# Will this change to a Trainium2 kernel pass its check?

The kernel runs 3 model parts in a row (pe, gru, lumina) on the 8 cores of one Trainium2 chip. It is written with Tile and Bass and kept as a source tree under src/, which a build step joins into one file. The check builds it, runs it in the instruction-level simulator with the race detector on, and compares the outputs with a reference. The source before the change passes.

## The change

~~~diff
--- a/src/pe/first.py
+++ b/src/pe/first.py
@@ -2,7 +2,7 @@
 from src.common.warm import warm
 from src.pe import attention, norm, project
 from src.pe.config import CHUNKS, TILES, by_block
-IDLE = {0: 6, 1: 4, 2: 4, 3: 4}
+IDLE = {0: 6, 1: 4}
 def blank(k, i):
     sb, j, h = k.sb, i // 2 % 2, i % 2
     cols = slice(640 * j, 640 * j + 640)
@@ -67,8 +67,8 @@
     f.stats(3)
     f.bias()
     f.scale(2)
+    f.gain()
     f.turn(2)
-    f.gain()
     f.scale(3)
     f.turn(3)
     f.more_gain()
@@ -78,7 +78,7 @@
     f.spread(0, 0, 1)
     f.stats(6)
     f.spread(0, 2, 3)
-    warm(k, project.BANK_SPARE, 3)
+    warm(k, project.BANK_SPARE, 6)
     f.ready(0)
     f.product(0, 1)
     f.turn(4)
--- a/src/pe/layer.py
+++ b/src/pe/layer.py
@@ -59,7 +59,7 @@
     own, read = own
     k.pe.after(k.dve, read)
     k.x.arrived(k.sp, "mix2")
-    k.stream.each(down_tail, 4, 1, [(k.pe, k.mod)])
+    k.stream.each(down_tail, 6, 2, [(k.pe, k.mod)])
     h2 = output.run(k, own.mark, lambda count: warm(k, banks.of("warm_wo"), count))
     tables.use(k, tables.GELU)
     mod.send(k, read, h2)
~~~

## Review

The diff touches src/pe/first.py in three places: the IDLE table, the order of f.gain and f.turn(2), and a warm count. What do IDLE, gain, turn and scale do?

~~~text
$ cat -n src/pe/first.py | sed -n '1,80p'
1	from src.common import banks, rope
2	from src.common.warm import warm
3	from src.pe import attention, norm, project
4	from src.pe.config import CHUNKS, TILES, by_block
5	IDLE = {0: 6, 1: 4, 2: 4, 3: 4}
6	def blank(k, i):
7	    sb, j, h = k.sb, i // 2 % 2, i % 2
8	    cols = slice(640 * j, 640 * j + 640)
9	    part, value = ((sb.pe_qa[64:128, h, cols], 0.0), (sb.pe_ka[64:128, h, cols], 1.0), (sb.pe_va[:, 5 * h : 5 * h + 5, 64:192], 1.0))[i // 4]
10	    k.pool.after(k.pool, k.pool.n)
11	    return k.pool.chain(k.nc.gpsimd.memset(part, value))
12	class First:
13	    def __init__(self, k, loads):
14	        self.k, self.loads, self.n, self.p = k, loads, norm.Norm(), project.Chunks()
15	        self.angles, self.fold, self.marks, self.tables = rope.Tables(k.sb.pe_angx, project.BANK_SPARE), project.Fold(), {}, {}
16	    def stats(self, *tiles):
17	        for t in tiles:
18	            norm.stats(self.k, self.n, t, self.loads.x[t])
19	            norm.rows(self.k, self.n, t)
20	            if t <= 5:
21	                self.blank(t + 2)
22	    def blank(self, *parts):
23	        for i in parts:
24	            self.p.blank = blank(self.k, i)
25	    def scale(self, t):
26	        norm.scale(self.k, self.n, t)
27	    def turn(self, t):
28	        norm.turn(self.k, self.n, t, banks.of("tile"), project.BANK_SPARE, IDLE.get(t, 0))
29	    def bias(self):
30	        project.fold_bias(self.k, self.fold, self.loads.qkv, self.loads.early)
31	    def gain(self):
32	        project.fold_gain(self.k, self.fold, self.loads.early)
33	    def more_gain(self):
34	        project.fold_more(self.k, self.fold)
35	    def ready(self, i):
36	        self.k.pe.after(self.k.act, self.fold.bias)
37	        self.k.pe.after(self.k.act, self.n.copied[min(4 * i + 3, TILES - 1)])
38	        for pair in self.fold.scaled:
39	            self.k.pe.after(*pair)
40	    def product(self, i, which):
41	        project.product(self.k, self.p, i, CHUNKS[i], which)
42	    def value_product(self, i, *tiles):
43	        self.marks[i] = project.value_product(self.k, self.p, i, CHUNKS[i], tiles)
44	    def values(self, i):
45	        project.values(self.k, self.p, i, CHUNKS[i], self.marks[i], self.fold.bias)
46	    def spread(self, i, *parts):
47	        sb, c = self.k.sb, CHUNKS[i]
48	        self.loads.angles.done(self.k.pool)
49	        jobs = [(sb.pe_angn[:, a, c[0] : c[0] + c[1]], by_block(out, c)) for a, out in enumerate((sb.pe_cosT, sb.pe_sinT))]
50	        self.make = self.angles.spread(self.k, jobs, parts)
51	    def table(self, i):
52	        self.tables[i] = self.make()
53	    def angled(self, i, which):
54	        project.angled(self.k, self.p, i, CHUNKS[i], self.tables[i], which)
55	    def summed(self, i, which, line=None, bank=None):
56	        project.summed(self.k, self.p, i, CHUNKS[i], which, line or self.k.act, bank)
57	def run(k, loads):
58	    f = First(k, loads)
59	    loads.consts.done(k.pe)
60	    f.blank(0, 1)
61	    f.stats(0, 1)
62	    f.scale(0)
63	    f.turn(0)
64	    f.stats(2)
65	    f.scale(1)
66	    f.turn(1)
67	    f.stats(3)
68	    f.bias()
69	    f.scale(2)
70	    f.turn(2)
71	    f.gain()
72	    f.scale(3)
73	    f.turn(3)
74	    f.more_gain()
75	    f.stats(4)
76	    f.stats(5)
77	    f.scale(4)
78	    f.spread(0, 0, 1)
79	    f.stats(6)
80	    f.spread(0, 2, 3)
~~~

The file shows that gain calls project.fold_gain, turn calls norm.turn with project.BANK_SPARE and an idle count, and rope.Tables also takes BANK_SPARE (lines 15, 28, 32). What scale and warm wait on is not shown there. Hazards to weigh: BANK_SPARE, shared by the warms and the angle tables, and an engine order changed by moving gain. In src/pe/project.py, named in that import, what do fold_gain, fold_bias and fold_more write, and with which waits?

~~~text
$ cat -n src/pe/project.py | sed -n '1,75p'
1	from src.common import banks, rope
2	from src.common.names import ACT, ALU, P
3	from src.pe.config import KC
4	BANK_Q, BANK_K, BANKS_TURN, BANK_V, BANK_SPARE = (banks.of(n) for n in ("q", "k", "pair", "v", "spare"))
5	BY_ACT, BY_DVE = range(2), (range(2, 4), range(4, KC))
6	class Fold:
7	    scaled, bias = [], 0
8	def fold_bias(k, f, weights, early):
9	    nc, sb = k.nc, k.sb
10	    weights.done(k.pe)
11	    early.done(k.pe)
12	    ps, pv = sb.bank(BANK_Q), sb.bank(BANK_K)[:, 0:P]
13	    for i in range(2):
14	        for c in range(KC):
15	            nc.tensor.matmul(ps[:, i : i + 1], lhsT=sb.w_qkv[:, i, c], rhs=sb.v_ba[:, c : c + 1], start=(c == 0), stop=False)
16	        inst = nc.tensor.matmul(ps[:, i : i + 1], lhsT=sb.v_bqkv[:, i], rhs=sb.k_ones[0:1, 0:1], start=False, stop=True)
17	    f.qk = k.pe.mark(inst)
18	    for c in range(KC):
19	        nc.tensor.matmul(pv, lhsT=sb.v_ba[:, c : c + 1].broadcast_to([P, P]), rhs=sb.w_qkv[:, 2, c], start=(c == 0), stop=False)
20	    f.v = k.pe.mark(nc.tensor.matmul(pv, lhsT=sb.k_ones[0:1, :], rhs=sb.v_bqkv[:, 2], start=False, stop=True))
21	    k.act.after(k.pe, f.v)
22	    f.bias = k.act.mark(nc.scalar.copy(sb.pe_cvb[:, :], pv))
23	def fold_gain(k, f, early):
24	    nc, sb = k.nc, k.sb
25	    early.done(k.dve)
26	    gains = k.dve.chain(nc.vector.tensor_copy(sb.v_gaf[:, :], sb.v_ga[:, :]))
27	    k.act.after(k.dve, gains)
28	    for c in BY_ACT:
29	        inst = nc.scalar.activation(out=sb.w_qkv[:, :, c], in_=sb.w_qkv[:, :, c], func=ACT.Copy, scale=sb.v_gaf[:, c : c + 1])
30	    f.scaled = [(k.act, k.act.mark(inst))]
31	    k.dve.after(k.pe, f.v)
32	    nc.vector.tensor_copy(sb.v_cqk[:, :], sb.bank(BANK_Q)[:, 0:2])
33	    fold_more(k, f, BY_DVE[0])
34	def fold_more(k, f, chunks=BY_DVE[1]):
35	    for c in chunks:
36	        inst = k.nc.vector.tensor_scalar_mul(k.sb.w_qkv[:, :, c], k.sb.w_qkv[:, :, c], k.sb.v_gaf[:, c : c + 1])
37	    f.scaled.append((k.dve, k.dve.mark(inst)))
38	class Chunks:
39	    def __init__(self):
40	        self.raw, self.angled, self.turns, self.values = {}, {}, {}, {}
41	def product(k, s, i, chunk, which):
42	    nc, sb = k.nc, k.sb
43	    _, _, t0, n, _, _ = chunk
44	    ps = sb.bank((BANK_Q, BANK_K)[which])[:, 0:n]
45	    k.pe.after(k.act, s.raw.get((i - 1, which)))
46	    for c in range(KC):
47	        inst = nc.tensor.matmul(ps, lhsT=sb.w_qkv[:, which, c], rhs=sb.pe_hT[:, c, t0 : t0 + n], start=(c == 0), stop=(c == KC - 1))
48	    k.act.after(k.pe, k.pe.mark(inst))
49	    k.act.after(k.dve, s.angled.get((i - 2, which)))
50	    s.raw[i, which] = k.act.mark(nc.scalar.activation(out=sb.pe_qb[:, i % 2, which, 0:n], in_=ps, func=ACT.Identity, bias=sb.v_cqk[:, which : which + 1], scale=1.0))
51	def value_product(k, s, i, chunk, tiles):
52	    nc, sb = k.nc, k.sb
53	    _, _, t0, n, _, _ = chunk
54	    ps = sb.bank(BANK_V)[:, 0:n]
55	    k.pe.after(k.dve, s.values.get(i - 1))
56	    for t in tiles:
57	        for c in range(KC):
58	            at = t0 + t * P
59	            inst = nc.tensor.matmul(ps[:, t * P : (t + 1) * P], lhsT=sb.pe_hT[:, c, at : at + P], rhs=sb.w_qkv[:, 2, c], start=(c == 0), stop=(c == KC - 1))
60	    return k.pe.mark(inst)
61	def angled(k, s, i, chunk, tables, which):
62	    sb = k.sb
63	    _, _, t0, n, _, _ = chunk
64	    cols, before = slice(t0, t0 + n), s.turns.get((i - 1, which))
65	    k.dve.after(k.act, tables)
66	    s.angled[i, which] = rope.products(
67	        k, sb.pe_qb[:, i % 2, which, 0:n], (k.act, s.raw[i, which]), sb.pe_cosT[:, cols], sb.pe_sinT[:, cols],
68	        sb.pe_t1[:, which, 0:n], sb.pe_t2[:, which, 0:n], before.turned if before else None,
69	    )
70	def summed(k, s, i, chunk, which, line, bank=None):
71	    sb = k.sb
72	    _, _, t0, n, _, _ = chunk
73	    cols, dst, before = slice(t0, t0 + n), (sb.pe_qa, sb.pe_ka)[which], s.turns.get((i - 1, which))
74	    if before:
75	        before.hold(k.pe)
~~~

fold_gain queues work on ACT and DVE and scales w_qkv in place; ACT waits for f.v, the mark of the last PE matmul of fold_bias, in fold_bias (lines 20-21), and for the DVE copy of the gains in fold_gain (line 27); DVE waits for f.v in fold_gain (line 31). Whether norm.turn depends on its place before the fold is open. The pe package's norm, imported in first.py line 3, decides it: what do scale and turn wait on, and what does the idle count do?

~~~text
$ cat -n src/pe/norm.py | sed -n '1,75p'
1	from src.common import consts
2	from src.common.warm import warm
3	from src.common.names import ALU
4	from src.pe.config import CHUNKS, EPS, KC
5	class Norm:
6	    def __init__(self):
7	        self.stats, self.roots, self.rows, self.turned, self.copied = {}, {}, {}, {}, {}
8	def stats(k, s, t, x_batch):
9	    nc, sb, slot = k.nc, k.sb, t % 3
10	    x = sb.pe_x[:, t]
11	    x_batch.done(k.dve)
12	    nc.vector.bn_stats(sb.v_st[:, slot, 0], x[:, 0:512])
13	    m = k.dve.mark(nc.vector.bn_stats(sb.v_st[:, slot, 1], x[:, 512:1024]))
14	    k.dve.after(k.dve, m)
15	    s.stats[t] = k.dve.mark(nc.vector.bn_aggr(sb.v_mv[:, slot], sb.v_st[:, slot].rearrange("p a b -> p (a b)")))
16	def rows(k, s, t):
17	    nc, sb, slot = k.nc, k.sb, t % 3
18	    rs = sb.v_rs[:, slot : slot + 1]
19	    k.pool.after(k.dve, s.stats[t])
20	    k.pool.chain(nc.gpsimd.tensor_scalar_add(rs, sb.v_mv[:, slot, 1:2], EPS))
21	    s.roots[t] = k.pool.mark(consts.inverse_root(k, rs, 1))
22	def scale(k, s, t):
23	    nc, sb, slot = k.nc, k.sb, t % 3
24	    k.dve.after(k.pool, s.roots[t])
25	    k.dve.after(k.dve, s.stats[t])
26	    k.dve.after(k.pe, s.turned.get(t - 4))
27	    s.rows[t] = k.dve.mark(
28	        nc.vector.tensor_scalar(out=sb.pe_hn[:, t % 4], in0=sb.pe_x[:, t], scalar1=sb.v_mv[:, slot, 0:1], scalar2=sb.v_rs[:, slot : slot + 1], op0=ALU.subtract, op1=ALU.mult)
29	    )
30	def turn(k, s, t, banks, spare, idle):
31	    nc, sb, bank = k.nc, k.sb, banks[t % 2]
32	    ps = sb.bank_bf(bank).rearrange("p (k t) -> p k t", k=KC)
33	    warm(k, spare, idle)
34	    k.pe.after(k.dve, s.rows[t])
35	    k.pe.after(k.act, s.copied.get(t - 2))
36	    for c in range(KC):
37	        inst = nc.tensor.transpose(ps[:, c], sb.pe_hn[:, t % 4, c:1024:KC], sb.k_ident[:, :])
38	    s.turned[t] = k.pe.mark(inst)
39	    first, blocks, at, n, _, _ = CHUNKS[min(t // 4, 2)]
40	    dst = sb.pe_hT[:, :, at : at + n].rearrange("p k (c i b) -> p k i c b", c=8, i=blocks)[:, :, t - first]
41	    k.act.after(k.pe, s.turned[t])
42	    s.copied[t] = k.act.mark(nc.scalar.copy(dst, ps.rearrange("p k (c b) -> p k c b", b=16)))
~~~

norm.turn writes a tile bank after s.rows and s.copied, and warm comes first on the spare bank (lines 33-38); scale waits on s.turned four tiles back (line 26). Open hazards: tile banks against BANK_Q, warm against a spare reader, and stream.each with 6 and 2 in layer.py. Where do each, down_tail, class Tables and the table behind banks.of stand?

~~~text
$ grep -rnE 'down_tail|def each|stream\.|def warm|\bwarm\(|class Tables|"spare"|def of\b|spare|class Stream|Stream\(' src
src/main.py:17:        self.stream, self.x = Stream(tc, self.sp), Exchange(tc, nc)
src/pe/first.py:81:    warm(k, project.BANK_SPARE, 3)
src/pe/norm.py:30:def turn(k, s, t, banks, spare, idle):
src/pe/norm.py:33:    warm(k, spare, idle)
src/pe/output.py:30:        k.stream.wait(k.pe, f"w_o{i}")
src/pe/output.py:76:    warm(3)
src/pe/output.py:78:    warm(5)
src/pe/layer.py:30:    up, (down, down_tail, down_last) = load.up_weights(k), load.down_weights(k)
src/pe/layer.py:32:        k.stream.push(key, out, in_)
src/pe/layer.py:46:            k.stream.push(key, out, in_)
src/pe/layer.py:47:        k.stream.each(down_last, 4, 8)
src/pe/layer.py:62:    k.stream.each(down_tail, 4, 1, [(k.pe, k.mod)])
src/pe/layer.py:63:    h2 = output.run(k, own.mark, lambda count: warm(k, banks.of("warm_wo"), count))
src/pe/mlp.py:16:            k.stream.wait(k.pe, f"w_up{j // 4}")
src/pe/mlp.py:47:                    k.stream.wait(k.pe, f"w_dn{j // 4}")
src/pe/mlp.py:56:    k.stream.wait(k.pe, "w_dn_last")
src/pe/project.py:4:BANK_Q, BANK_K, BANKS_TURN, BANK_V, BANK_SPARE = (banks.of(n) for n in ("q", "k", "pair", "v", "spare"))
src/gru/output.py:18:            k.stream.wait(k.pe, f"g_w_o{i}")
src/gru/layer.py:9:            k.stream.push(key, out, in_, [(k.pe, mark), (k.dve, k.x2_moved)])
src/gru/layer.py:27:        warm(k, banks.of("warm_gru"), 2)
src/gru/steps.py:38:        k.stream.wait(k.pe, f"g_w_back{i}")
src/gru/steps.py:68:        k.stream.wait(k.pe, f"g_w_in{i}")
src/schedule.py:49:        warm(k, banks.of("warm_wo2"), 2)
src/common/warm.py:1:def warm(k, bank, count):
src/common/banks.py:8:    ("spare", (7,), "start", "qkv", ()),
src/common/banks.py:66:def of(name):
src/common/stream.py:2:class Stream:
src/common/stream.py:21:    def each(self, loads, most, chunks, free=()):
src/common/rope.py:2:class Tables:
src/lumina/output.py:11:        k.stream.wait(k.pe, f"l_w_o{i}")
src/lumina/output.py:45:    warm(k, BANK_SPARE, 3)
src/lumina/layer.py:4:        k.stream.push(key, out, in_, [(k.pe, k.up_done[7])])
src/lumina/layer.py:7:        k.stream.pieces(key, pieces, [(k.pe, k.down_done)], 2)
src/lumina/mlp.py:11:        k.stream.wait(k.pe, key)
src/lumina/mlp.py:32:    k.stream.wait(k.pe, "l_down")
src/lumina/mlp.py:48:        warm(k, BANKS_DOWN[0], 1)
src/lumina/mod.py:21:        k.stream.wait(k.pe, f"l_mod{i}")
src/lumina/fold.py:13:            self.k.stream.wait(line, f"l_qkv{i}")
~~~

The listing puts class Stream and each in src/common/stream.py (lines 2 and 21), the spare bank at bank 7 in banks.py line 8, and down_tail in layer.py lines 30 and 62. Does each(loads, most, chunks, free) change the number of semaphores, the counts waited on or the queue order when 4, 1 become 6, 2?

~~~text
$ cat -n src/common/stream.py | sed -n '1,60p'
1	LANES = 6
2	class Stream:
3	    def __init__(self, tc, sp):
4	        self.sp = sp
5	        self.sems = [tc.alloc_semaphore(f"stream_{i}") for i in range(LANES)]
6	        self.count = 0
7	        self.at = {}
8	    def push(self, key, out, in_, free=(), most=LANES):
9	        i, lane = self.count, self.count % LANES
10	        if i >= most:
11	            self.arrived(self.sp, i - most)
12	        for line, mark in free:
13	            self.sp.after(line, mark)
14	        self.sp.e.dma_start(out=out, in_=in_).then_inc(self.sems[lane], 16)
15	        self.at[key] = i
16	        self.count += 1
17	    def pieces(self, key, parts, free=(), most=LANES):
18	        for i, (out, in_) in enumerate(parts):
19	            self.push((key, i), out, in_, free, most)
20	        self.at[key] = self.count - 1, len(parts)
21	    def each(self, loads, most, chunks, free=()):
22	        for key, out, in_ in loads:
23	            parts = [(out[:, i : i + chunks], in_[:, i : i + chunks]) for i in range(0, out.shape[1], chunks)]
24	            self.pieces(key, parts, free, most)
25	    def wait(self, line, key):
26	        last, count = self.at[key] if isinstance(self.at[key], tuple) else (self.at[key], 1)
27	        for i in range(max(last - count + 1, last - LANES + 1), last + 1):
28	            self.arrived(line, i)
29	    def arrived(self, line, i):
30	        lane, value = i % LANES, 16 * (i // LANES + 1)
31	        name = f"stream_{lane}"
32	        if line.seen.get(name, 0) < value:
33	            line.e.wait_ge(self.sems[lane], value)
34	            line.seen[name] = value
~~~

The grep before it also shows push in layer.py lines 32 and 46, each in lines 47 and 62, and the unpacking of down_tail in line 30. What is on the stream before line 62, and what does k.mod order there?

~~~text
$ cat -n src/pe/layer.py | sed -n '15,85p'
15	        self.x = [Batch(tc, f"x{t}") for t in range(TILES)]
16	def start(k):
17	    loads = Loads(k)
18	    load.x_and_weights(k, loads.x, loads.qkv)
19	    consts.load(k, loads.consts)
20	    tables.use(k, tables.GATES)
21	    vectors.load_early(k, loads.early)
22	    load.angles(k, loads.angles)
23	    k.pid = k.nc.partition_id()
24	    vectors.load_late(k, loads.late)
25	    return loads
26	def run(k):
27	    nc, sb = k.nc, k.sb
28	    loads = start(k)
29	    loads.x[TILES - 1].done(k.sp)
30	    up, (down, down_tail, down_last) = load.up_weights(k), load.down_weights(k)
31	    for key, out, in_ in (*load.output_weights(k), *up[:6]):
32	        k.stream.push(key, out, in_)
33	    projected, s = first.run(k, loads)
34	    k.pe.after(k.act, projected.tables)
35	    k.cols = vectors.turn(k, loads.late, project.BANK_SPARE)
36	    silu = mod.condition(k, (k.pool, k.cols))
37	    own = []
38	    def load_behind_projections():
39	        k.sp.after(k.pe, projected.last)
40	        k.sp.after(k.pe, projected.turns[2, 0].turned)
41	        k.sp.after(k.dve, projected.turns[2, 0].raw)
42	        k.pool.after(k.dve, projected.turns[2, 0].raw)
43	        k.sp.after(k.pool, k.pool.mark(nc.gpsimd.memset(sb.pe_xo[:, 1], 0.0)))
44	        load.own_rows(k, loads.own)
45	        for key, out, in_ in (*lumina_load.mod_weights(k), *up[6:], *down):
46	            k.stream.push(key, out, in_)
47	        k.stream.each(down_last, 4, 8)
48	    projected.late[2] = load_behind_projections
49	    def after_maxes():
50	        own.append(output.Own(k, loads.own, s.wide.read[s.wide.count - 1]))
51	        def column(j):
52	            k.pe.after(*s.narrow.read[s.narrow.count - 1])
53	            k.mod = mod.columns(k, silu, (j,))
54	        calls = [*(lambda j=j: column(j) for j in range(9)), lambda: own.append(mod.keep(k, k.mod))]
55	        for i, call in enumerate(own[0].calls()):
56	            calls.insert(2 * i, call)
57	        return calls
58	    attention.run(k, projected, s, after_maxes)
59	    own, read = own
60	    k.pe.after(k.dve, read)
61	    k.x.arrived(k.sp, "mix2")
62	    k.stream.each(down_tail, 4, 1, [(k.pe, k.mod)])
63	    h2 = output.run(k, own.mark, lambda count: warm(k, banks.of("warm_wo"), count))
64	    tables.use(k, tables.GELU)
65	    mod.send(k, read, h2)
66	    act, x2_mark = mlp.up(k, h2)
67	    tables.use(k, tables.GATES)
68	    for line in (k.act, k.dve):
69	        k.x.departed(line, k.x.so_far())
70	    gru_layer.prefetch(k, lumina_load.projection_weights(k))
71	    lumina_layer.prefetch_early(k)
72	    k.gains = mod.gains(k)
73	    entry = gru_layer.Entry(k, gru_layer.small_loads(k, [(k.pe, k.wo_done)]))
74	    angles = lumina_layer.Angles(k)
75	    y = mlp.down(k, act, x2_mark, entry.chunk)
76	    return y, entry, angles
~~~

stream.py lines 8-34: push i waits for load i-most, lanes are i modulo 6, and wait covers up to six last pieces; 6 waits on the same lane's previous load. layer.py line 62 keeps k.mod as a PE mark that SP waits for before each tail piece; later tail readers were not shown there. Next the spare bank: does rope.Tables, seen in first.py line 15, put unread data in it?

~~~text
$ cat -n src/common/rope.py | sed -n '1,45p'
1	from src.common.names import P
2	class Tables:
3	    def __init__(self, wide, bank):
4	        self.wide, self.bank, self.turned, self.copied = wide, bank, 0, 0
5	    def spread(self, k, jobs, parts=range(4)):
6	        nc, copies = k.nc, [(i, h) for i in range(len(jobs)) for h in range(2)]
7	        k.pool.after(k.pe, self.turned)
8	        for i, h in (copies[part] for part in parts):
9	            angles = jobs[i][0]
10	            n = angles.shape[1]
11	            src = angles.unsqueeze(3).broadcast_to([P, n, 32, 2])
12	            spread = k.pool.mark(nc.gpsimd.tensor_copy(self.wide[:, 4 * i : 4 * i + n, h], src))
13	        return lambda: self.turn(k, jobs, spread)
14	    def turn(self, k, jobs, spread):
15	        nc, sb = k.nc, k.sb
16	        k.pe.after(k.pool, spread)
17	        k.pe.after(k.act, self.copied)
18	        ps = sb.bank_bf(self.bank)
19	        for i, (angles, _) in enumerate(jobs):
20	            for t in range(angles.shape[1]):
21	                src = self.wide[:, 4 * i + t].rearrange("p h i two -> p (h i two)")
22	                inst = nc.tensor.transpose(ps[:, (4 * i + t) * P : (4 * i + t + 1) * P], src, sb.k_ident[:, :])
23	        self.turned = k.pe.mark(inst)
24	        k.act.after(k.pe, self.turned)
25	        for i, (angles, out) in enumerate(jobs):
26	            cols = ps[:, 4 * i * P : (4 * i + angles.shape[1]) * P]
27	            self.copied = k.act.mark(nc.scalar.copy(out, cols.rearrange("p (t c b) -> p t c b", c=8, b=16)))
28	        return self.copied
29	class Turn:
30	    def __init__(self, raw, turned, read):
31	        self.raw, self.turned, self.read = raw, turned, read
32	    def hold(self, line):
33	        for pair in self.read:
34	            line.after(*pair)
35	def products(k, raw, raw_mark, cos, sin, t1, t2, free):
36	    k.dve.after(*raw_mark)
37	    k.dve.after(k.pe, free)
38	    k.nc.vector.tensor_mul(t1, raw, cos)
39	    return k.dve.mark(k.nc.vector.tensor_mul(t2, raw, sin))
40	def add(k, mark, bank, n, t1, t2, outs):
41	    nc, sb = k.nc, k.sb
42	    ps = sb.bank(bank)[:, 0:n]
43	    k.pe.after(k.dve, mark)
44	    nc.tensor.matmul(ps, lhsT=sb.k_ident[:, :], rhs=t1, start=True, stop=False)
45	    turned = k.pe.mark(nc.tensor.matmul(ps, lhsT=sb.k_turn[:, :], rhs=t2, start=False, stop=True))
~~~

rope.py lines 14-28 show PE transposing tables into the spare bank and ACT copying them out, with PE waiting there for that copy at the next table turn (line 17). A warm between a turn and its copy would overwrite it. In the rest of First's run in src/pe/first.py, does table() precede line 81, and what turns come after it?

~~~text
$ cat -n src/pe/first.py | sed -n '78,135p'
78	    f.spread(0, 0, 1)
79	    f.stats(6)
80	    f.spread(0, 2, 3)
81	    warm(k, project.BANK_SPARE, 3)
82	    f.ready(0)
83	    f.product(0, 1)
84	    f.turn(4)
85	    f.product(0, 0)
86	    f.scale(5)
87	    f.turn(5)
88	    f.table(0)
89	    f.stats(7)
90	    f.spread(1, 0, 1)
91	    f.scale(6)
92	    f.turn(6)
93	    f.value_product(0, 0, 1)
94	    f.stats(8)
95	    f.spread(1, 2, 3)
96	    f.scale(7)
97	    f.turn(7)
98	    f.value_product(0, 2, 3)
99	    f.angled(0, 1)
100	    f.angled(0, 0)
101	    f.stats(9)
102	    f.scale(8)
103	    f.summed(0, 1)
104	    f.summed(0, 0, k.dve)
105	    f.table(1)
106	    f.spread(2, 0, 1, 2, 3)
107	    f.blank(8, 9)
108	    f.ready(1)
109	    f.product(1, 1)
110	    f.turn(8)
111	    f.scale(9)
112	    f.turn(9)
113	    f.angled(1, 1)
114	    f.product(1, 0)
115	    s = attention.begin(k, f.p, f.n)
116	    s.early(k, 2)
117	    f.summed(1, 1)
118	    f.table(2)
119	    f.ready(2)
120	    f.product(2, 1)
121	    f.angled(1, 0)
122	    s.early(k, 2)
123	    f.values(0)
124	    f.summed(1, 0)
125	    f.product(2, 0)
126	    f.angled(2, 1)
127	    s.early(k, 1)
128	    f.summed(2, 1)
129	    s.early(k, 1)
130	    f.value_product(1, 0, 1)
131	    s.early(k, 2)
132	    f.value_product(1, 2, 3)
133	    f.values(1)
134	    p = f.p
135	    k.norms, p.tables = f.n, f.tables[2]
~~~

rope.py shows the spare bank holding angle tables until ACT has copied them. banks.py line 8 puts spare at bank 7 and line 66 defines of. Which banks do tile, q and k take, so that fold_gain's DVE read of BANK_Q and the tile turn moved behind it do not share a bank?

~~~text
$ cat -n src/common/banks.py | sed -n '1,75p'
1	from src.common.stages import STAGES
2	ROWS = (
3	    ("tile", (0, 1), "start", "qkv", ()),
4	    ("q", (2,), "start", "qkv", ()),
5	    ("k", (3,), "start", "qkv", ()),
6	    ("pair", (4, 5), "start", "qkv", ()),
7	    ("v", (6,), "start", "qkv", ()),
8	    ("spare", (7,), "start", "qkv", ()),
9	    ("max", (0, 1, 2), "att", "att", ()),
10	    ("max_first", (1, 2, 3, 4), "att", "att", ("max",)),
11	    ("score", (3, 4, 5), "att", "att", ("max_first",)),
12	    ("out", (6, 7), "att", "att", ()),
13	    ("own", (1, 2), "att", "att", ("max", "max_first")),
14	    ("mod", (0,), "att", "att", ("max",)),
15	    ("wo", (0, 1, 2, 3), "wo", "wo", ()),
16	    ("norm_b", (0, 1), "wo", "wo", ("wo",)),
17	    ("wo_b", (6,), "wo", "wo", ()),
18	    ("norm", (4, 5), "wo", "wo", ()),
19	    ("warm_wo", (3,), "wo", "wo", ("wo",)),
20	    ("up", (0, 1, 2, 3, 6, 7, 4, 5), "up", "up", ()),
21	    ("down", (0, 1, 2, 3), "down", "down", ()),
22	    ("rows0", (4, 7), "gru_out", "gru_out", ()),
23	    ("gate_rx", (0, 1), "gru", "gru", ()),
24	    ("gate_z", (2, 3), "gru", "gru", ()),
25	    ("gate_h", (4,), "gru", "gru", ()),
26	    ("state", (5, 6), "down", "gru", ()),
27	    ("warm_gru", (7,), "gru", "gru", ()),
28	    ("shift", (7, 3), "gru", "gru", ("gate_z", "warm_gru")),
29	    ("angles", (1,), "gru", "gru", ("gate_rx",)),
30	    ("late", (1, 3), "gru", "gru_out", ("gate_rx", "gate_z", "shift", "angles")),
31	    ("norm_x", (0, 2), "gru_out", "l_in", ()),
32	    ("rows1_late", (5,), "gru_out", "l_in", ()),
33	    ("down_last", (5,), "l_in", "l_in", ("rows1_late",)),
34	    ("warm_in", (3,), "l_in", "l_in", ()),
35	    ("pack", (0, 1, 2), "l_qkv", "l_qkv", ()),
36	    ("mean", (3, 4), "l_qkv", "l_qkv", ()),
37	    ("l_v", (6, 7), "l_qkv", "l_qkv", ()),
38	    ("l_score", (0, 1, 2), "l_att", "l_att", ()),
39	    ("l_max", (3, 4, 5), "l_att", "l_att", ()),
40	    ("l_out", (3, 4, 5), "l_att", "l_att", ("l_max",)),
41	    ("l_row", (6, 7), "l_att", "l_att", ()),
42	    ("warm_att", (7,), "l_att", "l_att", ("l_row",)),
43	    ("early", (7,), "l_att", "l_att", ("l_row", "warm_att")),
44	    ("part", (0, 1, 2, 6), "l_wo", "l_wo", ()),
45	    ("sum", (7, 0), "l_wo", "l_wo", ("part",)),
46	    ("rows1_early", (2,), "l_wo", "l_wo", ("part",)),
47	    ("l_norm", (3, 4), "l_wo", "l_wo", ()),
48	    ("warm_wo2", (5,), "l_wo", "l_wo", ()),
49	    ("down_late", (5,), "l_wo", "l_wo", ("warm_wo2",)),
50	    ("rows0_late", (6,), "l_wo", "l_wo", ("part",)),
51	    ("gate", (0, 2), "l_ff", "l_ff", ()),
52	    ("gated", (1, 6), "l_ff", "l_ff", ()),
53	    ("part2", (3, 4, 5, 7), "l_down", "l_down", ()),
54	    ("sum2", (0, 6), "l_down", "l_down", ()),
55	    ("rows2", (1, 2), "l_down", "l_down", ()),
56	)
57	def checked(rows):
58	    stage, table = STAGES.index, {}
59	    for i, (name, banks, first, last, _) in enumerate(rows):
60	        for other, others, a, b, _ in rows[:i]:
61	            meet = stage(first) <= stage(b) and stage(a) <= stage(last) and set(banks) & set(others)
62	            assert not meet or other in rows[i][4], (other, name)
63	        table[name] = banks
64	    return table
65	TABLE = checked(ROWS)
66	def of(name):
67	    banks = TABLE[name]
68	    return banks[0] if len(banks) == 1 else banks
~~~

The tile banks are 0 and 1, q is 2, k is 3 and spare is 7 (banks.py lines 3-8); the first table turn stands at line 88, after the warm of line 81, so spare and fold banks are separate. What do down_tail's keys and slices address, which readers use that tile, and where are its bytes placed?

~~~text
$ grep -rnE 'def down_weights|w_dn|w_down|pe_dn|w_o\b|k\.mod\b|down_last|"mix2"|def columns' src
src/main.py:30:        "lumina_w_q": by_column, "lumina_w_k": by_column, "lumina_w_v": by_column, "lumina_w_o": by_row,
src/main.py:31:        "lumina_w_gate": by_column, "lumina_w_up": by_column, "lumina_w_down": by_row,
src/pe/output.py:30:        k.stream.wait(k.pe, f"w_o{i}")
src/pe/output.py:38:            inst = nc.tensor.matmul(ps, lhsT=sb.w_o[:, r, m * P : (m + 1) * P], rhs=sb.pe_mixall[:, r, A], start=(r == 0), stop=(r == KC - 1))
src/pe/output.py:47:    k.x.arrived(k.pe, "mix2")
src/pe/output.py:52:            w = sb.w_o[:, r, m * P : (m + 1) * P]
src/pe/layer.py:30:    up, (down, down_tail, down_last) = load.up_weights(k), load.down_weights(k)
src/pe/layer.py:47:        k.stream.each(down_last, 4, 8)
src/pe/layer.py:53:            k.mod = mod.columns(k, silu, (j,))
src/pe/layer.py:54:        calls = [*(lambda j=j: column(j) for j in range(9)), lambda: own.append(mod.keep(k, k.mod))]
src/pe/layer.py:61:    k.x.arrived(k.sp, "mix2")
src/pe/layer.py:62:    k.stream.each(down_tail, 4, 1, [(k.pe, k.mod)])
src/pe/mlp.py:47:                    k.stream.wait(k.pe, f"w_dn{j // 4}")
src/pe/mlp.py:48:            w = sb.w_dn[:, j] if j < DN_HEAD else sb.w_dn_tail[:, j - DN_HEAD]
src/pe/mlp.py:56:    k.stream.wait(k.pe, "w_dn_last")
src/pe/mlp.py:58:        inst = k.nc.tensor.matmul(ps, lhsT=k.sb.w_dn_last[:, j, cols], rhs=k.sb.pe_hid[:, j], start=(j == 0), stop=(j == HC - 1))
src/pe/plan.py:7:    ("w_o", W_O, (P, 8, 1024), BF, "start", "wo"),
src/pe/plan.py:9:    ("w_dn_last", W_DN, (P, 32, 2 * P), BF, "att", "l_wo"),
src/pe/plan.py:10:    ("w_dn", W_DN + 16384, (P, DN_HEAD, DN_COLS), BF, "att", "down"),
src/pe/plan.py:11:    ("w_dn_tail", DN_TAIL_AT, (P, 32 - DN_HEAD, DN_COLS), BF, "up", "down"),
src/pe/load.py:21:    src = k.ins["pe_w_o"][:, :].rearrange("(k p) n -> p k n", p=128)
src/pe/load.py:22:    return [(f"w_o{i}", k.sb.w_o[:, 4 * i : 4 * i + 4], src[:, 4 * i : 4 * i + 4]) for i in range(2)]
src/pe/load.py:26:def down_weights(k):
src/pe/load.py:27:    src, sb = k.ins["pe_w_down"][:, :].rearrange("(j p) n -> p j n", p=128), k.sb
src/pe/load.py:30:        w, at = (sb.w_dn, 4 * g) if g < head else (sb.w_dn_tail, 4 * (g - head))
src/pe/load.py:31:        out.append((f"w_dn{g}", w[:, at : at + 4], src[:, 4 * g : 4 * g + 4, 0:DN_COLS]))
src/pe/load.py:32:    return out[:head], out[head:], [("w_dn_last", sb.w_dn_last[:, :, :], src[:, :, DN_COLS:1024])]
src/gru/output.py:18:            k.stream.wait(k.pe, f"g_w_o{i}")
src/gru/output.py:27:                    lhs = sb.g_w_o[:, c, at : at + P]
src/gru/state.py:6:def columns(matrix, parity, groups=slice(0, GROUPS)):
src/gru/plan.py:8:    ("g_w_o", W0 + 55296, (P, 6, 768), BF, "down", "l_wo"),
src/gru/load.py:10:    return by_unit("g_w_o", k.sb.g_w_o, k.ins["gru_w_o"])
src/schedule.py:35:        mlp.output_chunk(k, y, 7, *mlp.late_chunk(k, 7, banks.of("down_last")))
src/common/banks.py:33:    ("down_last", (5,), "l_in", "l_in", ("rows1_late",)),
src/lumina/output.py:11:        k.stream.wait(k.pe, f"l_w_o{i}")
src/lumina/output.py:17:        w = sb.l_w_o[:, chunk, m * P : (m + 1) * P]
src/lumina/mlp.py:40:            inst = nc.tensor.matmul(ps, lhsT=sb.l_w_down[:, j, m * P : (m + 1) * P], rhs=sb.l_hid[:, j], start=(j == 0), stop=(j == HC - 1))
src/lumina/plan.py:8:    ("l_w_o", W0 + 13824, (P, 2, 1536), BF, "down", "l_wo"),
src/lumina/plan.py:12:    ("l_w_down", W0 + 72192, (P, 4, 1536), BF, "gru", "l_down"),
src/lumina/plan.py:70:HEADS_USE = ("k_mats", "k_minus", "pe_y0", "g_hT", "g_w_o", "g_b_o", "g_yT", "l_qa", "l_ka", "l_va", "l_m2", "l_PT", "l_lnr", "l_rl", "l_mix", "l_w_o", "l_send", "l_recv")
(48 lines in all)
~~~

load.py lines 26-32 give each w_dn{g} key four row chunks of w_down, so step 2 cuts two pieces per tail key where step 1 cut four; mlp.py line 47 waits by the same key. plan.py line 11 puts w_dn_tail at DN_TAIL_AT from stage up, while layer.py line 62 loads before output.run. What else in plan.py lies at those bytes, and until which stage?

~~~text
$ cat -n src/pe/plan.py | sed -n '1,80p'
1	from src.common.names import BF, F32, P
2	W_QKV, W_O, W_UP, W_DN, A0 = 4096, 10240, 26624, 92160, 157696
3	X_TILES = W_DN + 45056
4	DN_HEAD, DN_COLS, DN_TAIL_AT = 12, 6 * P, W_DN + 34816
5	ROWS = (
6	    ("w_qkv", W_QKV, (P, 3, 8, P), BF, "start", "qkv"),
7	    ("w_o", W_O, (P, 8, 1024), BF, "start", "wo"),
8	    ("w_up", W_UP, (P, 8, 8, 512), BF, "start", "up"),
9	    ("w_dn_last", W_DN, (P, 32, 2 * P), BF, "att", "l_wo"),
10	    ("w_dn", W_DN + 16384, (P, DN_HEAD, DN_COLS), BF, "att", "down"),
11	    ("w_dn_tail", DN_TAIL_AT, (P, 32 - DN_HEAD, DN_COLS), BF, "up", "down"),
12	    ("pe_x", X_TILES, (P, 10, 1024), BF, "start", "qkv"),
13	    ("pe_hT", A0, (P, 8, 1280), BF, "start", "qkv"),
14	    ("pe_hn", W_DN + 32768, (P, 4, 1024), BF, "start", "qkv"),
15	    ("pe_qb", A0 + 20736, (P, 2, 2, 512), BF, "start", "qkv"),
16	    ("pe_t1", A0 + 26624, (P, 2, 512), BF, "start", "qkv"),
17	    ("pe_t2", W_DN + 40960, (P, 2, 512), BF, "start", "qkv"),
18	    ("pe_cvb", A0 + 28672, (P, P), F32, "start", "qkv"),
19	    ("pe_qa", A0 + 29184, (P, 2, 1280), BF, "start", "att"),
20	    ("pe_ka", A0 + 34304, (P, 2, 1280), BF, "start", "att"),
21	    ("pe_va", A0 + 39424, (P, 10, 256), BF, "start", "att"),
22	    ("pe_cosT", A0 + 44544, (P, 1280), BF, "start", "qkv"),
23	    ("pe_sinT", A0 + 47104, (P, 1280), BF, "start", "qkv"),
24	    ("pe_mixall", A0 + 49664, (P, 8, 160), BF, "start", "wo"),
25	    ("v_bqkv", A0 + 53504, (1, 3, P), BF, "start", "qkv"),
26	    ("pe_angn", A0 + 52224, (P, 2, 10, 32), BF, "start", "qkv"),
27	    ("pe_angx", W_DN + 43008, (P, 8, 2, 32, 2), BF, "start", "qkv"),
28	    ("pe_PT0", A0, (P, 10, 512), BF, "att", "att"),
29	    ("pe_PT1", A0 + 10240, (P, 10, 512), BF, "att", "att"),
30	    ("pe_m2", A0 + 20480, (P, 2, 4, 2), F32, "att", "att"),
31	    ("pe_m1", A0 + 20608, (P, 2, 4), BF, "att", "att"),
32	    ("pe_ln", A0 + 20672, (P, 512), F32, "att", "att"),
33	    ("pe_rl", A0 + 22720, (P, 512), F32, "att", "att"),
34	    ("pe_mix", A0 + 24768, (P, 8, 160), BF, "att", "wo"),
35	    ("pe_xo", A0 + 44544, (P, 2, 1024), BF, "att", "att"),
36	    ("pe_x2e", W_QKV, (P, 8, 160), F32, "att", "up"),
37	    ("pe_x2", A0, (P, 8, 160), F32, "up", "l_wo"),
38	    ("pe_x2b", A0 + 5120, (P, 8, 160), BF, "wo", "wo"),
39	    ("pe_c", A0 + 7680, (P, 8, 128), F32, "wo", "wo"),
40	    ("pe_cb", A0 + 11776, (P, 8, 32), F32, "wo", "wo"),
41	    ("pe_sq", A0 + 12800, (P, 8, 160), BF, "wo", "wo"),
42	    ("pe_h2", A0 + 15360, (P, 8, 160), BF, "wo", "up"),
43	    ("pe_rstd", A0 + 17920, (P, 2, 160), F32, "wo", "wo"),
44	    ("pe_hid", A0 + 29184, (P, 32, 160), BF, "up", "l_wo"),
45	    ("pe_y0", A0 + 19200, (P, 8, 160), BF, "down", "l_wo"),
46	    ("pe_y0n", A0 + 21760, (P, 2, 1024), BF, "down", "l_wo"),
47	)
~~~

The tail runs from 92160+34816=126976 to 126976+20*768*2=157696; of the rows of src/pe/plan.py, the overlapping ones pe_hn, pe_t2, pe_angx and pe_x all end at stage qkv (plan.py lines 2-4, 11-17, 27). Open: warm's body, and the marks and waits behind the moved fold. Does warm wait or mark anything, and what do mark and after do to a semaphore?

~~~text
$ grep -rnE 'class Line|def (after|mark|chain|warm|done)|then_inc|wait_ge|seen|self\.n\b|range\(count\)|warm\.py|k_ident|k_warm|start=True' src/common
src/common/warm.py:1:def warm(k, bank, count):
src/common/warm.py:3:    for _ in range(count):
src/common/warm.py:4:        k.nc.tensor.matmul(k.sb.bank(bank), lhsT=k.sb.k_ident[:, :], rhs=rhs, start=True, stop=True)
src/common/sections.py:13:            line.e.nop().then_inc(fin, 1)
src/common/lines.py:1:class Line:
src/common/lines.py:5:        self.n = 0
src/common/lines.py:6:        self.seen = {}
src/common/lines.py:7:    def mark(self, inst):
src/common/lines.py:8:        inst.then_inc(self.sem, 1)
src/common/lines.py:9:        self.n += 1
src/common/lines.py:10:        return self.n
src/common/lines.py:11:    def chain(self, inst):
src/common/lines.py:15:    def after(self, line, value):
src/common/lines.py:16:        if value and self.seen.get(line.name, 0) < value:
src/common/lines.py:17:            self.e.wait_ge(line.sem, value)
src/common/lines.py:18:            self.seen[line.name] = value
src/common/lines.py:21:        self.name, self.sem, self.n = name, tc.alloc_semaphore(f"batch_{name}"), 0
src/common/lines.py:23:        engine.dma_start(out=out, in_=in_).then_inc(self.sem, 16)
src/common/lines.py:24:        self.n += 16
src/common/lines.py:26:    def done(self, line):
src/common/lines.py:27:        if line.seen.get(self.name, 0) < self.n:
src/common/lines.py:28:            line.e.wait_ge(self.sem, self.n)
src/common/lines.py:29:            line.seen[self.name] = self.n
src/common/stream.py:14:        self.sp.e.dma_start(out=out, in_=in_).then_inc(self.sems[lane], 16)
src/common/stream.py:32:        if line.seen.get(name, 0) < value:
src/common/stream.py:33:            line.e.wait_ge(self.sems[lane], value)
src/common/stream.py:34:            line.seen[name] = value
src/common/results.py:28:        line.e.nop().then_inc(self.got, 1)
src/common/consts.py:19:    sb.k_ident, sb.k_turn, sb.k_head, sb.k_ones = (sb.k_mats[:, i] for i in range(4))
src/common/rope.py:22:                inst = nc.tensor.transpose(ps[:, (4 * i + t) * P : (4 * i + t + 1) * P], src, sb.k_ident[:, :])
src/common/rope.py:44:    nc.tensor.matmul(ps, lhsT=sb.k_ident[:, :], rhs=t1, start=True, stop=False)
src/common/vectors.py:54:    k.act.after(k.pe, k.pe.mark(nc.tensor.transpose(ps, sb.v_rows[0:n, :], sb.k_ident[0:n, 0:n])))
src/common/exchange.py:35:                    gpsimd.nop().then_inc(sem, value)
src/common/exchange.py:38:        if line.seen.get(key, 0) < value:
src/common/exchange.py:39:            line.e.wait_ge(sem, value)
src/common/exchange.py:40:            line.seen[key] = value
src/common/exchange.py:45:            if line.seen.get(name, 0) < count:
src/common/exchange.py:46:                line.e.wait_ge(sem, count)
src/common/exchange.py:47:                line.seen[name] = count
src/common/softmax.py:17:        inst = nc.tensor.matmul(ps[:, at : at + m], lhsT=q, rhs=keys[:, k0 + at : k0 + at + m], start=True, stop=True)
(43 lines in all)
~~~

The last lines show warm issuing count start=True matmuls, with no wait or mark among the matched lines; its line 2, which sets rhs, was not printed. Marks increment the line's own semaphore by 1 and after waits for a value (lines.py 7-18). Does the changed kernel pass the check, with the tail's later stream users outside pe weighed but unread?

## Verdict

1. The change moves fold_gain before turn(2), removes the idle warms of turns 2 and 3, raises one warm from 3 to 6, and loads down_tail in pieces of two row chunks with a window of 6.
2. Fold: ACT scales w_qkv after f.v (project.py 21, 29), and DVE waits for f.v (31). turn(2) uses PE and ACT on tile bank 0 (norm.py 31); the fold uses banks 2 and 3 (banks.py 3-5). Its waits point to marks issued earlier, so no cycle appears. ready still makes PE wait for the scaled marks (first.py 38).
3. Spare bank 7: in First the first table turn is at first.py 88, after the warm at 81. Fewer warms remove no wait on the lines seen (norm.py 33-35).
4. Stream, the weightiest risk: with window 6, load i waits for i-6, the previous load on its own lane (stream.py 9-11), so two loads of a lane do not overlap. Each tail key now has two pieces instead of four; stream.py stores that count, and wait covers both pieces (20, 26-28; mlp.py 47).
5. Of the rows of src/pe/plan.py, tail bytes 126976 to 157696 overlap pe_hn, pe_t2, pe_angx and pe_x, of stage qkv. Each piece still carries k.mod, and the mix2 wait stands ahead (layer.py 61-62).
6. Open: later window-2 lumina loads get shifted lanes; their window rule counts differences, so a failure is unlikely. Likely outcome: passes.

Forecast: passes.

## The check

~~~text
tile_stack_pe_gru_lumina.py: 47 modules, 2240 lines
Relative error of output 0 in the simulator: 2.944e-03
Relative error of output 1 in the simulator: 4.073e-03
Relative error of output 2 in the simulator: 4.555e-03
1 passed
~~~

## What the pass rests on

The check passed. Window 6 at layer.py line 62 equals LANES in stream.py line 1, so load i waits for the previous load of its lane. Do lines in lib/concourse state when the simulator calls a semaphore use a SemaphoreRace?

~~~text
$ grep -rnE 'SemaphoreRace|[Ss]emaphore race|sem_race' lib/concourse
(library or docs, not printed)
~~~

layer.py line 62 issues its loads on one engine. Do the pages in docs say when increments of two loads to one semaphore are ordered?

~~~text
$ grep -rnE '[Ss]emaphore ?[Rr]ace|race detector|RaceCondition|FIFO|in order|out of order' docs
(library or docs, not printed)
~~~

The first grep pointed to lib/concourse/race_detector.pyi line 42, where SemaphoreRace is a kind of RaceCondition; in docs, 05-dma-engines.md lines 131 and 425 concern queue order, and line 425 says that, on a given queue of a single SDMA engine, the end of one descriptor shows that those ahead of it have finished reading, but not that they have finished writing. What does race_detector.pyi say of overlapping increments?

~~~text
$ cat -n lib/concourse/race_detector.pyi | sed -n '1,75p'
(library or docs, not printed)
~~~

Line 131 of 05-dma-engines.md, under HWDGE ordering, is the part nearest to the pushes of stream.py. Do its words, or others on semaphore counts in that page, say whether two loads in flight on one semaphore are told apart?

~~~text
$ grep -rnE 'HWDGE ordering|semaphore.*(increment|count|order)|same semaphore' docs/trainium-docs/engines/05-dma-engines.md
(library or docs, not printed)
~~~

race_detector.pyi line 42 does not say when a semaphore race is raised; 05-dma-engines.md line 152, to which the grep pointed, says that a second load in flight on one semaphore can fill the count meant for the first. The DMA page supports the lane rule of stream.py. Does the kernel fail once the window of the tail loads in layer.py line 62 exceeds LANES, so that a load starts before its lane's previous one has arrived?

The window of 6 in layer.py line 62 equals LANES, so SP starts tail load i after load i-6, the previous one on the same lane semaphore, has arrived (stream.py lines 9-11). The five tail keys give ten pieces of two row chunks. With window 12, pieces seven to ten go out while pieces one to four on their lanes may be in flight. Increments of both can then meet the waits of mlp.py line 47, so the run should stop with a semaphore race.

~~~diff
--- a/src/pe/layer.py
+++ b/src/pe/layer.py
@@ -59,7 +59,7 @@
     own, read = own
     k.pe.after(k.dve, read)
     k.x.arrived(k.sp, "mix2")
-    k.stream.each(down_tail, 6, 2, [(k.pe, k.mod)])
+    k.stream.each(down_tail, 12, 2, [(k.pe, k.mod)])
     h2 = output.run(k, own.mark, lambda count: warm(k, banks.of("warm_wo"), count))
     tables.use(k, tables.GELU)
     mod.send(k, read, h2)
~~~

Semaphore race: the simulator should raise SemaphoreRace on a stream lane semaphore, where a wait for a load can be met by increments of the load six later on that lane.

~~~text
tile_stack_pe_gru_lumina.py: 47 modules, 2240 lines
E   concourse.bass_interp.WorkerRaceCondition: Worker process crashed during simulation: 1 (exit code 1), 2 (exit code 1), 3 (exit code 1), 4 (exit code 1), 5 (exit code 1), 6 (exit code 1), 7 (exit code 1), 8 (exit code 1)
E   Worker 1 raised bass_rust.SemaphoreRace: SP (I-1614) waits for semaphore $110 stream_4 >= 48, which can be met by SP (I-998) (incremented it to 48) and also by SP (I-1606) (incremented it to 64): on hardware the wait may pass after either.
E   (The other workers' errors are in this exception's `raised`, and on stderr.)
1 failed
~~~

## Why

The changed kernel passed. In src/common/stream.py, load i increments the semaphore of lane i modulo 6, and push makes SP wait for load i minus most. With most at 6 in src/pe/layer.py line 62, that is the previous load on the same lane. Raising most to 12 alone brought SemaphoreRace: SP's wait for stream_4 >= 48 could be met by the increment to 48 or by the one to 64. By stream.py line 30 these counts belong to loads 16 and 22, successive on that lane. The reported wait is SP's, not the PE wait of mlp.py line 47. The runs do not isolate the two-chunk pieces, the moved fold_gain or the warm counts.

Across these sources, down_tail windows of 4 and 6, not above the six lanes, held, and 12 failed.

Read before the verdict: src/pe/first.py:1-80, src/pe/project.py:1-75, src/pe/norm.py:1-75, src/common/stream.py:1-60, src/pe/layer.py:15-85, src/common/rope.py:1-45, src/pe/first.py:78-135, src/common/banks.py:1-75, src/pe/plan.py:1-80.
